# Will this change to a Trainium2 kernel pass its check?

The kernel runs 3 model parts in a row (falcon, hunyuan, whisper) on the 8 cores of one Trainium2 chip. It is written with Tile and Bass and kept as a source tree under src/, which a build step joins into one file. The check builds it, runs it in the instruction-level simulator with the race detector on, and compares the outputs with a reference. The source before the change passes.

## The change

~~~diff
--- a/src/common/arena.py
+++ b/src/common/arena.py
@@ -11,6 +11,7 @@
         return f"{name}_{self.serial}"
     def tile(self, name, shape, dtype, offset):
         assert offset + bytes_of(shape, dtype) <= END, (name, shape, offset)
+        print("TILE", self._name(name), shape, offset, bytes_of(shape, dtype))
         return self.sbuf.tile(list(shape), dtype, name=self._name(name), offset=offset)
     def bank(self, name, shape, dtype, bank):
         return self.psum.tile(list(shape), dtype, name=self._name(name), offset=BANK * bank)
--- a/src/common/layout.py
+++ b/src/common/layout.py
@@ -48,12 +48,13 @@
     xot=(1, 2), mxt=(3,), acc=(0, 1, 2),
     cacc=(0, 1), cs=(3, 4, 7, 3, 0, 1, 4, 7), css=(2,), ctp=(5,), cpv=(6,), m2t=(2,), coacc=(0, 1, 7),
     mean=(3,), var=(4,), gps=(5, 6, 5), bps=(7,), xps=(6, 7),
-    up=(0, 1, 2, 3, 4, 5), dn=(0, 1, 2, 3, 4, 5), sum=(0,),
+    up=(0, 1, 2, 3, 4, 5), dn=(0, 1, 2, 3, 4, 0, 1, 2, 3, 4, 0, 1, 2, 3, 4, 0, 1, 0),
 )
 WHISPER = dict(memT=R1, w_up=R0, w_down=R0 + 12800, w_coO=R0 + 25600, w_coC=R0 + 28160)
 WHISPER_EARLY = EARLY + [(R4 + 9280, R4 + 17856), (R1 + 25344, R3)]
-WHISPER_KEPT = [(R3, E2), (R1 + 15360, R1 + 16896), (R5, R5 + 11072), (R1 + 16896, R1 + 25344), (R0 + 29440, R5),
-                (R4, R4 + 9280), (R4 + 17856, R0), (R2, R2 + 16896), (R2 + 19712, R1)]
+WHISPER_BESIDE = [(R3, E2), (R1 + 15360, R1 + 16896), (R5, R5 + 11072), (R4 + 17856, R0), (R0 + 31744, R5)]
+WHISPER_BEHIND = [(R1 + 16896, R1 + 25344), (R0 + 29440, R0 + 31744), (R4, R4 + 9280), (R2, R2 + 16896), (R2 + 19712, R1)]
+WHISPER_KEPT = WHISPER_BESIDE + WHISPER_BEHIND
 WHISPER_BANKS = dict(
     lnA=(5,), hT=(7, 5), b_qkv=(2,), xres=(3,), qk=(6,), v=(7,),
     qkT=(5,), qkcT=(7,), s=(6, 5, 7), sPT=(6,), smix=(5,),
@@ -82,6 +83,9 @@
     ffn = _of(HUNYUAN, w_up=16896, part=8448, w_down=16896, gate=5632, hid=9216, t4=6336, xb=2112, u3=4608,
               recv=33792, cAll=16896, rall=3072, x2tok=2112)
     _apart("whisper's first weights beside hunyuan's ffn", ffn + HUNYUAN_KEPT + WHISPER_EARLY)
+    down = _of(HUNYUAN, part=8448, w_down=16896, hid=9216, t4=6336, recv=33792, x2tok=2112)
+    down += _of(WHISPER, memT=15360)
+    _apart("whisper's first stages beside hunyuan's down projection", down + HUNYUAN_KEPT + WHISPER_EARLY + WHISPER_BESIDE)
     late = _of(WHISPER, memT=15360, w_up=12800, w_down=12800, w_coO=2560, w_coC=1280)
     outg = (HUNYUAN["outg"], HUNYUAN["outg"] + 2816)
     _apart("whisper's x beside its own tiles", late + WHISPER_KEPT + WHISPER_EARLY + [outg])
--- a/src/hunyuan/ffn.py
+++ b/src/hunyuan/ffn.py
@@ -1,7 +1,8 @@
 from src.common.base import ALU, AXX, BF, ENG, F32, block
 from src.common.evacuate import ACT, copy, gelu, hi_lo
 from src.common.ordering import scoped
-from src.common.tensor import accumulate, chain
+from src.common.tensor import accumulate
+from src.common.topology import arms
 from src.hunyuan.config import D, HALF, HT, KT, NT, SL
 def alloc_ffn(k):
     k.hid = k.at("hid", [128, HT, NT, 128], BF)
@@ -38,7 +39,8 @@
     for kt in range(KT):
         for ht in range(HT):
             up_matmul(k, ups[ht], 0, ht, [kt])
-    meanwhile()
+        if kt in meanwhile:
+            meanwhile[kt]()
     for ht in range(HT):
         up_finish(k, ups[ht], 0, ht)
 @scoped
@@ -46,38 +48,45 @@
     up = k.bank("up", [128, 8, HALF], F32)
     up_matmul(k, up, 1, ht)
     up_finish(k, up, 1, ht)
-@scoped
-def down_matmul(k, tt):
-    nc = k.nc
-    part = k.part.next()
-    for c0, c1 in ((0, 512), (512, 1024), (1024, D)):
-        d = k.bank("dn", [128, 512], F32)
-        k.wdn.moving(nc, d[:, 0:c1 - c0], lambda ht: k.hid[:, ht, tt, :], slice(c0, c1))
-        copy(nc, ACT, part[:, c0:c1], d[:, 0:c1 - c0])
-    k.exchange.broadcast(k.recv[tt][:], part[:], alone=tt == NT - 1, rearrange="R p (S n) -> S p R n", sizes={"n": SL})
-@scoped
-def down_finish(k, tt, on_pe=False):
-    nc = k.nc
-    r, o = k.recv[tt], k.o.next()
-    if not on_pe:
-        t4 = k.t4.next()
-        nc.vector.tensor_tensor(t4[:], r[:, 0:4, :], r[:, 4:8, :], ALU.add)
-        nc.vector.tensor_tensor(t4[:, 0:2, :], t4[:, 0:2, :], t4[:, 2:4, :], ALU.add)
-        nc.vector.tensor_tensor(t4[:, 0, :], t4[:, 0, :], t4[:, 1, :], ALU.add)
-        total, t = t4[:, 0, :], t4[:, 1, :]
-    else:
-        ps, t = k.bank("sum", [128, SL], F32), k.t4.next()[:, 0, :]
-        chain(nc, ps[:], [(k.ident[:], r[:, i, :]) for i in range(8)])
-        total = ps[:]
-    nc.vector.tensor_tensor(t, total, k.gsl[:], ALU.mult)
-    nc.vector.tensor_tensor(o[:], t, k.x2tok[:, tt, :], ALU.add)
-    gather_rows(k, tt, o)
-def gather_rows(k, tt, o):
-    rows = k.outg[tt]
-    store = lambda: rows.store(k.nc.sync, k.out[block(tt), :])
-    if tt == 0:
-        rows.share(k.exchange, o[:])
-        store()
-    else:
-        rows.to_rank0(k.exchange, o[:], own=True, then=store, engines=(ENG.Pool, ENG.SP))
+class Down:
+    def __init__(self, k):
+        self.k, self.parts = k, {}
+        self.units = {f"D{tt}{c}": (lambda tt=tt, c=c: self.chunk(tt, c)) for tt in range(NT) for c in range(3)}
+    def chunk(self, tt, c):
+        k, nc = self.k, self.k.nc
+        if c == 0:
+            self.parts[tt] = k.part.next()
+        part, cols = self.parts[tt], slice(512 * c, min(512 * c + 512, D))
+        d = k.bank("dn", [128, 512], F32)[:, 0:cols.stop - cols.start]
+        k.wdn.moving(nc, d, lambda ht: k.hid[:, ht, tt, :], cols)
+        def out():
+            copy(nc, ACT, part[:, cols], d)
+            if cols.stop == D:
+                k.exchange.broadcast(k.recv[tt][:], part[:], rearrange="R p (S n) -> S p R n", sizes={"n": SL})
+        return out
+    def tile(self, tt):
+        with self.k.nc.named_scope(f"down_tile{tt}"):
+            for c in range(3):
+                self.chunk(tt, c)()
+    def finish(self, tt):
+        k, nc = self.k, self.k.nc
+        with nc.named_scope(f"down_finish{tt}"):
+            r, o, t4 = k.recv[tt], k.o.next(), k.t4.next()
+            nc.vector.tensor_tensor(t4[:], r[:, 0:4, :], r[:, 4:8, :], ALU.add)
+            nc.vector.tensor_tensor(t4[:, 0:2, :], t4[:, 0:2, :], t4[:, 2:4, :], ALU.add)
+            nc.vector.tensor_tensor(t4[:, 0, :], t4[:, 0, :], t4[:, 1, :], ALU.add)
+            nc.vector.tensor_tensor(t4[:, 1, :], t4[:, 0, :], k.gsl[:], ALU.mult)
+            nc.vector.tensor_tensor(o[:], t4[:, 1, :], k.x2tok[:, tt, :], ALU.add)
+            if tt == 0:
+                k.outg[tt].share(k.exchange, o[:])
+                k.outg[tt].store(nc.sync, k.out[block(tt), :])
+            else:
+                k.outg[tt].to_rank0(k.exchange, o[:], own=True)
+    def store(self, *tts):
+        k = self.k
+        with k.nc.named_scope("down_store"):
+            for _, rank in arms(k.tc, ENG.SP):
+                if rank == 0:
+                    for tt in tts:
+                        k.outg[tt].store(k.nc.sync, k.out[block(tt), :])
 
--- a/src/hunyuan/plan.py
+++ b/src/hunyuan/plan.py
@@ -10,7 +10,7 @@
     alloc_cross, co_part, cq_group, cq_norm, cross_scores, cross_turn, cross_values, plan_text, text_gain, text_kv,
     text_norm, text_share, text_turn, turn_mix2,
 )
-from src.hunyuan.ffn import alloc_ffn, down_finish, down_matmul, prepare_up, up_first, up_second
+from src.hunyuan.ffn import alloc_ffn, prepare_up, up_first, up_second
 from src.hunyuan.mod import mod_finish, mod_matvec, plan_wmod, silu_cond
 from src.hunyuan.norm2 import centre, deviation, gate_rows, own_gate, residual_rows, split_gate
 from src.hunyuan.oproj import load_own_rows, o_group, residual_base, square, turn_mix
@@ -150,7 +150,7 @@
     co_part(k, accs, 8, KT)
     mod_finish(k, k.m345[:, :, 2 * KT:3 * KT], k.modT[:, 3 * KT:4 * KT], k.vecT[:, 3 * KT:4 * KT])
     split_gate(k)
-def ffn(k, load_next):
+def ffn_up(k, load_next):
     nc = k.nc
     centre(k)
     for g in (0, 4, 8):
@@ -168,17 +168,11 @@
     prepare_up(k, 0, KT)
     own_gate(k)
     load_next()
-    up_first(k, lambda: residual_rows(k))
+    up_first(k, {4: lambda: residual_rows(k)})
+    for ht in range(HT):
+        up_second(k, ht)
+def down_tiles(k):
     k.recv = [k.at("recv", [128, 8, SL], BF, plus=2816 * i) for i in range(NT)]
     k.outg = [Rows(k.at("outg", [128, 8, SL], BF, plus=2816 * i)) for i in range(NT)]
-    k.exchange.open(Block([*k.recv, *k.outg], 12))
-    for ht in range(HT):
-        up_second(k, ht)
-    for tt in range(NT):
-        if tt >= 2:
-            down_finish(k, tt - 2)
-        down_matmul(k, tt)
-    warm_pe(k, 11, 7)
-    down_finish(k, 4)
-    down_finish(k, 5, on_pe=True)
+    return [*k.recv, *k.outg]
 
--- a/src/schedule.py
+++ b/src/schedule.py
@@ -1,7 +1,9 @@
+from src.common.exchange import Block
 from src.falcon import plan as falcon
 from src.falcon.context import Falcon
 from src.hunyuan import plan as hunyuan
 from src.hunyuan.context import Hunyuan
+from src.hunyuan.ffn import Down
 from src.whisper import plan as whisper
 from src.whisper.context import Whisper
 from src.whisper.loads import load_first as load_whisper
@@ -13,10 +15,13 @@
     hunyuan.to_self_attention(h)
     hunyuan.to_x1(h)
     hunyuan.to_x2(h)
-    hunyuan.ffn(h, load_next=lambda: load_whisper(w))
+    hunyuan.ffn_up(h, load_next=lambda: load_whisper(w))
+    tiles = [*hunyuan.down_tiles(h), *whisper.receive_tiles(w)]
+    program.exchange.open(Block(tiles, 12 + 20))
     whisper.take_rows(w, h.outg[0])
     whisper.start(w)
-    whisper.to_x1(w)
-    whisper.to_cross_mix(w)
+    down = Down(h)
+    whisper.to_x1(w, down)
+    whisper.to_cross_mix(w, down)
     whisper.to_output(w)
 
--- a/src/whisper/background.py
+++ b/src/whisper/background.py
@@ -5,7 +5,7 @@
 from src.whisper.config import HF, NF, NK
 from src.whisper.vectors import vector_units
 def background(k):
-    clash = lambda pending, name: pending[:1] == "T" and name[0] != "T" and pending[1] == name[1]
+    clash = lambda pending, name: pending[:1] == "T" and name[0] not in "TD" and pending[1] == name[1]
     return Background(k.stream, kv_units(k), clash, lambda: k.last)
 def kv_units(k):
     nc = k.nc
--- a/src/whisper/loads.py
+++ b/src/whisper/loads.py
@@ -22,10 +22,11 @@
     w_o = [Load(k.w_oO, [(k.w_oO[:, 0::2], wo[0:128]), (k.w_oO[:, 1::2], wo[192:320])])]
     w_o += [Load(k.w_oC, [(k.w_oC[:].rearrange("p q c -> p (q c)"), mid)])]
     w_qkv = [w.load(0) for w in k.w_qkv]
-    plan = [vectors(k), w_qkv, mem(0) + k.w_ck.loads(), mem(1, 2), w_o + mem(3)]
-    plan += [mem(4, 5) + k.w_cq.loads(), k.w_cv.loads()]
+    k.rest = [mem(3, 4), w_o + mem(5), k.w_cq.loads() + k.w_cv.loads()]
     k.first += [load.tile[:] for load in [*w_qkv, *k.w_ck.loads(), *k.w_cq.loads(), *k.w_cv.loads()]]
-    k.stream.section("whisper", plan)
+    k.stream.section("whisper", [vectors(k), w_qkv, mem(0) + k.w_ck.loads(), mem(1, 2)])
+def load_rest(k):
+    k.stream.section("whisper_rest", k.rest)
 def vectors(k):
     rows = [
         ("rowsA", D, ("g_a", "b_a")), ("rowsB", D, ("g_c", "b_c", "g_m", "b_m")),
--- a/src/whisper/plan.py
+++ b/src/whisper/plan.py
@@ -1,5 +1,4 @@
 from src.common.base import BF, F32, NC
-from src.common.exchange import Block
 from src.common.handover import Rows
 from src.whisper.background import background, swap_k, swap_v
 from src.whisper.config import CW, D, HF, NF, NK, T, TC
@@ -8,7 +7,7 @@
     co_projection, cross_mix, cross_norm, cross_out, cross_q, cross_q_tiles, cross_qc_tile, cross_scores,
     cross_softmax, cross_spread, cross_transpose, fold_cq, gather_cmix, spread_cq, swap_cq,
 )
-from src.whisper.loads import late_weights
+from src.whisper.loads import late_weights, load_rest
 from src.whisper.mlp import exchange_partials, final_residual, fold_up, gather_output, mlp, reduce_columns
 from src.whisper.project import o_projection, residual, residual_columns
 from src.whisper.self_attn import (
@@ -18,7 +17,7 @@
 from src.whisper.vectors import constants, feature_columns, late_constants, more_constants, qkv_bias, row_tables
 def take_rows(k, rows):
     k.x = rows.view(D, tokens=slice(0, T))
-def start(k):
+def receive_tiles(k):
     k.qkc_in = k.keep("qkc_in", [T, 2, 32], BF)
     k.cqc = k.keep("cqc", [T, 64], BF)
     k.MO = k.keep("MO", [128, NC, T], BF)
@@ -39,26 +38,36 @@
     shared = [
         k.qkc_in, k.cqc, k.MO, k.MC, k.X1, k.kx, k.kcr, k.vr, k.vo, k.CO, k.CM, k.X2, k.ST1, k.ST2, k.Y3, k.OUT,
     ]
+    k.first += [t[:] for t in shared if t is not k.OUT]
+    return shared
+def start(k):
     k.nc.scalar.preload_act_table_set("natural_log_exp_and_others")
     core_registers(k)
     constants(k)
-    k.exchange.open(Block(shared, 20))
-    k.first += [t[:] for t in shared if t is not k.OUT]
-def to_x1(k):
+def to_x1(k, down):
     k.bg = background(k)
+    k.bg.units.update(down.units)
     run, warm = k.bg.run, lambda n, bank=4: keep_warm(k, n, bank)
-    ln1_normalize(k)
+    down.tile(0)
+    down.tile(1)
     k.lnA, out = feature_columns(k, k.rowsA, "lnA", "lnA", F32)
     out()
-    warm(5)
+    qkv_bias(k)
+    down.finish(0)
+    load_rest(k)
+    down.tile(2)
+    down.finish(1)
+    more_constants(k)
+    down.tile(3)
+    ln1_normalize(k)
+    run("D40 D41")
     ln1_transpose(k)
-    warm(4)
-    qkv_bias(k)
+    run("D42")
     out = residual_columns(k)
     project_qkv(k, 0)
     project_qkv(k, 1)
     out()
-    more_constants(k)
+    down.finish(2)
     evacuate_qk(k)
     swap_c(k)
     project_qkv(k, 2)
@@ -67,36 +76,38 @@
     self_scores(k, 0)
     self_scores(k, 1)
     evacuate_v(k)
-    run("k_bias K00a K01a")
-    warm(2, 0)
+    run("k_bias K00a K01a D50")
     self_softmax(k, 0)
     self_softmax(k, 1)
     self_mix_transpose(k, (0, 1))
-    warm(1, 0)
     self_mix(k, (0, 1))
     gather_mixO(k)
-    run("K00b")
+    run("K00b D51")
     self_transposes_c(k)
     run("T10")
     self_scores(k, 2)
-    run("T11")
+    run("T11 D52")
     self_softmax(k, 2)
     run("K01b T20")
     self_mix_transpose(k, (2,))
-    warm(1)
     self_mix(k, (2,))
     gather_mixC(k)
     row_tables(k)
     late_constants(k)
     run("K10 K11 T21")
+    down.finish(3)
+    down.store(1, 2, 3)
     run("M0 own K20")
     k.res1 = residual(k, k.xb, 4, 0, "res1")
     o_projection(k, lambda: run("K21 T30"), lambda: run("T31"))
-def to_cross_mix(k):
+def to_cross_mix(k, down):
     bg, run, warm = k.bg, k.bg.run, lambda n, bank: keep_warm(k, n, bank)
     run("norms K30")
+    down.finish(4)
     run("T40 K31")
     fold_cq(k)
+    down.finish(5)
+    down.store(4, 5)
     bg.loads += late_weights(k)
     run("T41 M2")
     spread_cq(k)
~~~

## Review

The change moves hunyuan's down projection into whisper's first stages, so memory and banks of both kernels are now live together. The first question is which offsets, banks and kept ranges src/common/layout.py sets for both.

~~~text
$ cat -n src/common/layout.py | sed -n '1,80p'
1	KB = 1024
2	END = 207 * KB + 512
3	SHARED = (209920, END)
4	FALCON = dict(
5	    w_up0=0, w_up1=16 * KB,
6	    x_late=0,
7	    h_in=16 * KB,
8	    w_o=32 * KB,
9	    mix_in=48 * KB,
10	    outbuf=32 * KB,
11	    own=76 * KB,
12	    h2=64 * KB,
13	    x2=80 * KB,
14	    mix_src=88 * KB,
15	    x=92 * KB, xn=100 * KB, h=108 * KB, w_qkv=124 * KB, v=148 * KB, ka=153 * KB, qa=161 * KB, pt=169 * KB,
16	    mix=181 * KB, junk=182 * KB,
17	    w_up2=92 * KB, w_up3=108 * KB, w_down1=124 * KB, w_down2=140 * KB, recv=156 * KB, part=168 * KB,
18	    rest=181 * KB,
19	)
20	FALCON_KEPT = [(189 * KB, SHARED[0])]
21	FALCON_BANKS = dict(acc=(0, 1), s0=(2,), s1=(3,), st=(4,), pv=(6, 7))
22	R4 = 0
23	R0 = R4 + 24640
24	R5 = R0 + 32768
25	E1 = R5 + 13824
26	R2 = E1 + 21440
27	R1 = R2 + 34144
28	R3 = R1 + 30976
29	E2 = R3 + 16896
30	E3 = E2 + 23904
31	HUNYUAN = dict(
32	    wmod01=R2, bm01r=R2 + 11264, wqkv=R2 + 16896, bqkvr=R2 + 28512, cond=R2 + 29568, hrows=R2 + 29920,
33	    hT=R2, xh=R3, wmod2=R3 + 11264,
34	    w_o=R1, w_cq=R0, w_co=R2, qT=R4, kT=R4 + 3072, V=R4 + 6144, pt=R4 + 8288, mix=R4 + 22112,
35	    memx=R5, memT=R5 + 4096, wckv=R5 + 8192,
36	    wmod345=R0, p=R4, cpt=R4 + 4096, mix2=R4 + 7168, mix2T=R4 + 9984, q2=R4 + 12096, x2b=R4 + 13632, csq=R4 + 15744,
37	    qc=R5, cT=R5 + 3072, x2rows=R5 + 5184, rall=R5 + 8000, x2tok=R5 + 11072, cAll=R3,
38	    w_up=R1, part=R1 + 16896, w_down=R0, gate=R0 + 16896, hid=R0 + 22528,
39	    t4=R4, o=R4 + 5632, xb=R4 + 7168, u3=R4 + 17856, recv=R2, outg=R2 + 16896,
40	)
41	EARLY = [(E1, R2), (E2, E3)]
42	HUNYUAN_KEPT = [(E3, SHARED[0])]
43	HUNYUAN_BANKS = dict(
44	    condT=(5,), modps=(6, 7, 3), b01ps=(5,), bqkvps=(6,), turnh=(7,), turnv=(6,),
45	    tp=(0, 1, 2), qk=(3, 4), vv=(5, 6), tq=(7,),
46	    se=(0, 1, 2, 3, 4, 5, 0, 1, 2, 0, 1, 5), s=(0, 1), st=(2, 4), row=(7,), pv=(6,),
47	    ttp=(0, 1), kv=(4, 5), tkn=(6,),
48	    xot=(1, 2), mxt=(3,), acc=(0, 1, 2),
49	    cacc=(0, 1), cs=(3, 4, 7, 3, 0, 1, 4, 7), css=(2,), ctp=(5,), cpv=(6,), m2t=(2,), coacc=(0, 1, 7),
50	    mean=(3,), var=(4,), gps=(5, 6, 5), bps=(7,), xps=(6, 7),
51	    up=(0, 1, 2, 3, 4, 5), dn=(0, 1, 2, 3, 4, 5), sum=(0,),
52	)
53	WHISPER = dict(memT=R1, w_up=R0, w_down=R0 + 12800, w_coO=R0 + 25600, w_coC=R0 + 28160)
54	WHISPER_EARLY = EARLY + [(R4 + 9280, R4 + 17856), (R1 + 25344, R3)]
55	WHISPER_KEPT = [(R3, E2), (R1 + 15360, R1 + 16896), (R5, R5 + 11072), (R1 + 16896, R1 + 25344), (R0 + 29440, R5),
56	                (R4, R4 + 9280), (R4 + 17856, R0), (R2, R2 + 16896), (R2 + 19712, R1)]
57	WHISPER_BANKS = dict(
58	    lnA=(5,), hT=(7, 5), b_qkv=(2,), xres=(3,), qk=(6,), v=(7,),
59	    qkT=(5,), qkcT=(7,), s=(6, 5, 7), sPT=(6,), smix=(5,),
60	    memT=(0, 1), kv=(2, 3, 4), kv_late=(6, 7),
61	    x=(5, 6), gram=(7,),
62	    cqrows=(0,), cqgb=(5,), cq=(7,), cqT=(7,), cqcT=(5,),
63	    cs=(0, 3), PT=(0, 3, 1, 4), norm=(0,), co=(2,), coc=(5,),
64	    upgb=(4,), x2t=(7,), up=(0, 1, 2, 3, 4), dn=(7, 5, 0), ln3=(6,), red=(4,),
65	)
66	def _apart(what, spans):
67	    spans = sorted(spans)
68	    for (_, end), (start, _) in zip(spans, spans[1:]):
69	        assert end <= start, (what, end, start)
70	def _of(places, **sizes):
71	    return [(places[key], places[key] + size) for key, size in sizes.items()]
72	def check():
73	    for kept in (FALCON_KEPT, HUNYUAN_KEPT + EARLY, WHISPER_KEPT + WHISPER_EARLY):
74	        _apart("spans of a layer", kept + [SHARED])
75	    down = _of(FALCON, w_up0=32 * KB, outbuf=32 * KB, h2=12 * KB, own=3 * KB, x2=8 * KB, w_down1=32 * KB,
76	               recv=24 * KB, rest=8 * KB)
77	    first = _of(HUNYUAN, wmod01=11264, bm01r=5632, wqkv=11616, bqkvr=1056, cond=352, hrows=192)
78	    _apart("hunyuan's first weights beside falcon's down phase", down + FALCON_KEPT + first)
79	    x = [(FALCON["outbuf"], FALCON["outbuf"] + 24 * KB)]
80	    norm = _of(HUNYUAN, hT=16896, xh=11264, wmod2=5632, w_o=30976, memx=13824, qT=8288)
~~~

The lines give w_down at R0, part at R1+16896, t4 at R4, o at R4+5632, x2tok at R5+11072, recv at R2 and outg at R2+16896; WHISPER_BEHIND lists spans covering part, t4, o and recv. The arena places each tile. The question is how keep picks a span out of the listed order, and how tiles of both kernels share one pool.

~~~text
$ cat -n src/common/arena.py | sed -n '1,80p'
1	from src.common.base import bytes_of
2	from src.common.layout import END
3	BANK = 2048
4	class Arena:
5	    def __init__(self, tc, stack):
6	        self.sbuf = stack.enter_context(tc.sbuf_pool(name="arena", bufs=1))
7	        self.psum = stack.enter_context(tc.psum_pool(name="banks", bufs=1))
8	        self.serial = 0
9	    def _name(self, name):
10	        self.serial += 1
11	        return f"{name}_{self.serial}"
12	    def tile(self, name, shape, dtype, offset):
13	        assert offset + bytes_of(shape, dtype) <= END, (name, shape, offset)
14	        return self.sbuf.tile(list(shape), dtype, name=self._name(name), offset=offset)
15	    def bank(self, name, shape, dtype, bank):
16	        return self.psum.tile(list(shape), dtype, name=self._name(name), offset=BANK * bank)
17	class Frame:
18	    def __init__(self, arena, spans):
19	        self.arena, self.spans = arena, [list(span) for span in spans]
20	    def take(self, size):
21	        for span in self.spans:
22	            if span[0] + size <= span[1]:
23	                span[0] += size
24	                return span[0] - size
25	        raise MemoryError(f"{size} bytes, left: {self.spans}")
26	    def tile(self, name, shape, dtype):
27	        return self.arena.tile(name, shape, dtype, self.take(bytes_of(shape, dtype)))
28	class Ring:
29	    def __init__(self, arena, name, shape, dtype, offset=0, n=1, banks=None):
30	        self.arena, self.name, self.shape, self.dtype = arena, name, shape, dtype
31	        self.offset, self.banks, self.turn = offset, banks, 0
32	        self.n = n if banks is None else len(banks)
33	    def next(self):
34	        k, self.turn = self.turn % self.n, self.turn + 1
35	        if self.banks is not None:
36	            return self.arena.bank(self.name, self.shape, self.dtype, self.banks[k])
37	        return self.arena.tile(self.name, self.shape, self.dtype, self.offset + k * bytes_of(self.shape, self.dtype))
38	class Memory:
39	    def __init__(self, arena, places, kept, banks, **frames):
40	        self.arena, self.places, self.banks = arena, places, banks
41	        self.kept = Frame(arena, kept)
42	        self.frames = {name: Frame(arena, spans) for name, spans in frames.items()}
43	        self.taken = dict.fromkeys(banks, 0)
44	    def at(self, key, shape, dtype, name=None, plus=0):
45	        return self.arena.tile(name or key, shape, dtype, self.places[key] + plus)
46	    def keep(self, name, shape, dtype, frame=None):
47	        return self.frame(frame).tile(name, shape, dtype)
48	    def frame(self, name):
49	        return self.kept if name is None else self.frames[name]
50	    def ring(self, key, shape, dtype, n=1, frame=None):
51	        if key in self.banks:
52	            return Ring(self.arena, key, shape, dtype, banks=self.banks[key])
53	        if key in self.places:
54	            return Ring(self.arena, key, shape, dtype, self.places[key], n)
55	        return Ring(self.arena, key, shape, dtype, self.frame(frame).take(n * bytes_of(shape, dtype)), n)
56	    def bank(self, key, shape, dtype, at=None, name=None):
57	        if at is None:
58	            banks = self.banks[key]
59	            at = banks[self.taken[key] % len(banks)]
60	            self.taken[key] += 1
61	        return self.arena.bank(name or key, shape, dtype, at)
~~~

The arena takes kept tiles first-fit in span order, and Ring and bank cycle by index. The hazards are: kept whisper tiles landing on part, t4, o, recv or hid while hunyuan still uses them; recv at R2 beside kept spans; dn banks 0 to 4 against whisper's banks; and receive counts 12 plus 20. The question is how the present ffn file allocates part, t4 and o.

~~~text
$ cat -n src/hunyuan/ffn.py | sed -n '1,50p'
1	from src.common.base import ALU, AXX, BF, ENG, F32, block
2	from src.common.evacuate import ACT, copy, gelu, hi_lo
3	from src.common.ordering import scoped
4	from src.common.tensor import accumulate, chain
5	from src.hunyuan.config import D, HALF, HT, KT, NT, SL
6	def alloc_ffn(k):
7	    k.hid = k.at("hid", [128, HT, NT, 128], BF)
8	    k.part = k.ring("part", [128, D], BF, 3)
9	    k.u3 = k.ring("u3", [128, 8, HALF], F32, 3)
10	    k.t4 = k.ring("t4", [128, 4, SL], F32, 2)
11	    k.o = k.ring("o", [128, SL], BF, 2)
12	@scoped
13	def prepare_up(k, k0, k1):
14	    nc = k.nc
15	    if k0 == 0:
16	        s3 = k.s3 = k.keep("s3", [128, KT, 2], BF)
17	        hi_lo(nc, s3[:, :, 0], s3[:, :, 1], k.modT[:, KT:2 * KT])
18	        k.bps = k.bank("bps", [128, HT, 2], F32)
19	        k.bup = k.keep("bup", [128, HT])
20	    for kt in range(k0, k1):
21	        w, s, last = k.wup.row(kt), k.s3[:, kt, :], kt == KT - 1
22	        accumulate(nc, [(k.bps[:, ht, :], w[:, block(ht)], s, ht == 0 and kt == 0, last) for ht in range(HT)])
23	        nc.vector.tensor_scalar(k.wup.row(kt), k.wup.row(kt), k.modT[:, 2 * KT + kt:2 * KT + kt + 1], None, ALU.mult)
24	    if k1 == KT:
25	        nc.vector.tensor_reduce(k.bup[:], k.bps[:], AXX, ALU.add)
26	        nc.vector.tensor_tensor(k.bup[:], k.bup[:], k.vecT[:, k.vcol["b_up"]:k.vcol["b_up"] + HT], ALU.add)
27	def up_matmul(k, up, hf, ht, kts=None):
28	    k.wup.stationary(k.nc, up[:], lambda kt: k.cAll[hf][:, :, kt, :], block(ht), kts)
29	def up_finish(k, up, hf, ht):
30	    nc = k.nc
31	    u = k.u3.next()
32	    nc.vector.tensor_tensor(u[:], up[:], k.rall[:, :, HALF * hf:HALF * hf + HALF], ALU.mult)
33	    dst = k.hid[:, ht, 3 * hf:3 * hf + 3, :].rearrange("p i (r j) -> p r i j", r=8)
34	    gelu(nc, dst, u[:].rearrange("p r (i j) -> p r i j", j=16), k.bup[:, ht:ht + 1])
35	@scoped
36	def up_first(k, meanwhile):
37	    ups = [k.bank("up", [128, 8, HALF], F32) for ht in range(HT)]
38	    for kt in range(KT):
39	        for ht in range(HT):
40	            up_matmul(k, ups[ht], 0, ht, [kt])
41	    meanwhile()
42	    for ht in range(HT):
43	        up_finish(k, ups[ht], 0, ht)
44	@scoped
45	def up_second(k, ht):
46	    up = k.bank("up", [128, 8, HALF], F32)
47	    up_matmul(k, up, 1, ht)
48	    up_finish(k, up, 1, ht)
49	@scoped
50	def down_matmul(k, tt):
~~~

The ffn lines gave rings of part 3, t4 2 and o 2. The question is in which order whisper's start allocates tiles and its stages run beside the moved down chunks.

~~~text
$ cat -n src/whisper/plan.py | sed -n '1,80p'
1	from src.common.base import BF, F32, NC
2	from src.common.exchange import Block
3	from src.common.handover import Rows
4	from src.whisper.background import background, swap_k, swap_v
5	from src.whisper.config import CW, D, HF, NF, NK, T, TC
6	from src.whisper.context import core_registers, keep_warm
7	from src.whisper.cross_attn import (
8	    co_projection, cross_mix, cross_norm, cross_out, cross_q, cross_q_tiles, cross_qc_tile, cross_scores,
9	    cross_softmax, cross_spread, cross_transpose, fold_cq, gather_cmix, spread_cq, swap_cq,
10	)
11	from src.whisper.loads import late_weights
12	from src.whisper.mlp import exchange_partials, final_residual, fold_up, gather_output, mlp, reduce_columns
13	from src.whisper.project import o_projection, residual, residual_columns
14	from src.whisper.self_attn import (
15	    gather_mixC, gather_mixO, evacuate_qk, evacuate_v, ln1_normalize, ln1_transpose, project_qkv, self_mix,
16	    self_mix_transpose, self_scores, self_softmax, self_transposes, self_transposes_c, swap_c,
17	)
18	from src.whisper.vectors import constants, feature_columns, late_constants, more_constants, qkv_bias, row_tables
19	def take_rows(k, rows):
20	    k.x = rows.view(D, tokens=slice(0, T))
21	def start(k):
22	    k.qkc_in = k.keep("qkc_in", [T, 2, 32], BF)
23	    k.cqc = k.keep("cqc", [T, 64], BF)
24	    k.MO = k.keep("MO", [128, NC, T], BF)
25	    k.MC = k.keep("MC", [128, 2, T], BF)
26	    k.X1 = k.keep("X1", [128, NK, T], BF)
27	    k.kx = k.keep("kx", [128, HF], BF)
28	    k.kco = k.keep("kco", [128, HF], BF)
29	    k.kcr = k.keep("kcr", [128, HF], BF)
30	    k.vr = k.keep("vr", [128, NF, 192], BF)
31	    k.vo = k.keep("vo", [128, NF, 128], BF)
32	    k.CO = k.keep("CO", [128, NC, T], BF)
33	    k.CM = k.keep("CM", [64, NC, TC], BF)
34	    k.X2 = k.keep("X2", [128, NK, T], BF)
35	    k.ST1 = k.keep("ST1", [T, NC, 2])
36	    k.ST2 = k.keep("ST2", [T, NC, 2])
37	    k.Y3 = k.keep("Y3", [128, NK * T], BF)
38	    k.OUT = Rows(k.keep("OUT", [T, NC, CW], BF))
39	    shared = [
40	        k.qkc_in, k.cqc, k.MO, k.MC, k.X1, k.kx, k.kcr, k.vr, k.vo, k.CO, k.CM, k.X2, k.ST1, k.ST2, k.Y3, k.OUT,
41	    ]
42	    k.nc.scalar.preload_act_table_set("natural_log_exp_and_others")
43	    core_registers(k)
44	    constants(k)
45	    k.exchange.open(Block(shared, 20))
46	    k.first += [t[:] for t in shared if t is not k.OUT]
47	def to_x1(k):
48	    k.bg = background(k)
49	    run, warm = k.bg.run, lambda n, bank=4: keep_warm(k, n, bank)
50	    ln1_normalize(k)
51	    k.lnA, out = feature_columns(k, k.rowsA, "lnA", "lnA", F32)
52	    out()
53	    warm(5)
54	    ln1_transpose(k)
55	    warm(4)
56	    qkv_bias(k)
57	    out = residual_columns(k)
58	    project_qkv(k, 0)
59	    project_qkv(k, 1)
60	    out()
61	    more_constants(k)
62	    evacuate_qk(k)
63	    swap_c(k)
64	    project_qkv(k, 2)
65	    self_transposes(k)
66	    run("T00 T01")
67	    self_scores(k, 0)
68	    self_scores(k, 1)
69	    evacuate_v(k)
70	    run("k_bias K00a K01a")
71	    warm(2, 0)
72	    self_softmax(k, 0)
73	    self_softmax(k, 1)
74	    self_mix_transpose(k, (0, 1))
75	    warm(1, 0)
76	    self_mix(k, (0, 1))
77	    gather_mixO(k)
78	    run("K00b")
79	    self_transposes_c(k)
80	    run("T10")
~~~

Whisper start gave sixteen shared tiles plus kco in first-fit order. The question is how the receive block, the semaphore counts and the alone option of a broadcast work in the exchange.

~~~text
$ cat -n src/common/exchange.py | sed -n '1,80p'
1	from concourse import bass
2	from contextlib import ExitStack
3	from typing import NamedTuple, Sequence
4	from src.common.base import CHIP, NC
5	from src.common.topology import address_of, arms, mask_of, reaching
6	class Block(NamedTuple):
7	    tiles: list
8	    slots: int
9	class Move(NamedTuple):
10	    lanes: Sequence
11	    pieces: list
12	    @staticmethod
13	    def of(lanes, src, to):
14	        return Move(lanes, [(src, to)])
15	def arrivals(plan, rank):
16	    moves = [move for sender in range(NC) for move in plan(sender)]
17	    return sum(len(m.lanes) for m in moves if any(to == rank for _, dsts in m.pieces for to, _ in dsts))
18	class Group:
19	    def __init__(self, slot):
20	        self.slot, self.due, self.sources = slot, dict.fromkeys(range(NC), 0), {r: [] for r in range(NC)}
21	    def sent(self, rank, count, aps):
22	        self.due[rank] += count
23	        self.sources[rank] += aps
24	class Exchange:
25	    def __init__(self, tc, stack):
26	        self.tc, self.nc = tc, tc.nc
27	        self.cc = self.block = None
28	        stack.push(self._leave)
29	    def _leave(self, failed, *_):
30	        if failed is None:
31	            self.close()
32	    def open(self, block):
33	        self.close()
34	        self.block = ExitStack()
35	        opened = self.tc.collective(replica_groups=CHIP, sems=block.slots, shared_outs=[t[:] for t in block.tiles])
36	        self.cc = self.block.enter_context(opened)
37	        self.slots, self.groups = list(self.cc.sems), {}
38	    def close(self):
39	        if self.block is not None:
40	            for name in self.groups:
41	                self.settle(name)
42	            self.block.close()
43	        self.block = None
44	    def slot(self):
45	        return self.slots.pop(0)
46	    def _group(self, name):
47	        if name is None:
48	            return None, {}
49	        if name not in self.groups:
50	            self.groups[name] = Group(self.slot())
51	        return self.groups[name], dict(local_sem=self.groups[name].slot)
52	    def broadcast(self, out, src, group=None, alone=False, **pattern):
53	        slot = self.slot()
54	        group, local = self._group(group)
55	        count = self.cc.remote_dma_broadcast_einops(out, src, remote_sem=slot, **pattern, **local)
56	        for rank in range(NC) if group else ():
57	            group.sent(rank, self.nc.gpsimd.remote_dma_broadcast_local_sem_inc, [src])
58	        self.cc.wait_inc(slot, count, acquire=[out], block_collective=alone)
59	    def send(self, slot, plan, group=None, then=None, engines=()):
60	        group, local = self._group(group)
61	        seen = set()
62	        for arm, rank in arms(self.tc, *engines):
63	            taken, moves, sources = 0, [], []
64	            for lanes, pieces in plan(rank):
65	                mask = mask_of(lanes)
66	                assert not mask & taken, (rank, lanes)
67	                taken |= mask
68	                aimed = []
69	                for src, dsts in pieces:
70	                    to = [(dst, address_of(arm, core, lanes)) for core, dst in dsts]
71	                    aimed.append(([src], [bass.Dst(dst, rid=pa.rid, pnc=pa.pnc, write_sem=slot.sem) for dst, pa in to]))
72	                    sources.append(src)
73	                if len(aimed) == 1:
74	                    moves.append(bass.RemoteDMATransfer(dma_engine_mask=mask, srcs=aimed[0][0], dsts=aimed[0][1]))
75	                else:
76	                    how = dict(pieces=aimed, alu_op=bass.HOSTGEN_ALU_COPY)
77	                    moves.append(bass.RemoteDMATransfer(dma_engine_mask=mask, **how))
78	            if moves:
79	                self.cc.remote_dma_fused(moves, **local)
80	            if rank not in seen and group:
~~~

Slots are popped one per broadcast, deliver, to_rank0 or group, and every tile of the block is a shared output from opening; alone=True passes block_collective. The hazard on kept spans needs the widths. The question is which constants src/whisper/config.py, src/hunyuan/config.py and src/common/base.py set.

~~~text
$ grep -rnE '^[A-Z][A-Za-z0-9_, ]* = ' src
src/main.py:7:SPECS = (("falcon", spec_falcon), ("hunyuan", spec_hunyuan), ("whisper", spec_whisper))
src/hunyuan/config.py:2:T, D, H, E = 768, 1408, 16, 88
src/hunyuan/config.py:3:KT = D // 128
src/hunyuan/config.py:4:NT = T // 128
src/hunyuan/config.py:5:M_TXT, D_TXT = 256, 1024
src/hunyuan/config.py:6:HID = 6144 // 8
src/hunyuan/config.py:7:HT = HID // 128
src/hunyuan/config.py:8:SL = D // 8
src/hunyuan/config.py:9:OWN = T // 8
src/hunyuan/config.py:10:HALF = OWN // 2
src/hunyuan/config.py:11:SCALE = 0.106600358
src/hunyuan/config.py:12:EPS = 1e-6
src/whisper/config.py:2:T = 96
src/whisper/config.py:3:D = 1280
src/whisper/config.py:4:NK = 10
src/whisper/config.py:5:CW = 160
src/whisper/config.py:6:HF = 768
src/whisper/config.py:7:NF = 6
src/whisper/config.py:8:UP = 640
src/whisper/config.py:9:NM = 5
src/whisper/config.py:10:EPS = 1e-5
src/whisper/config.py:11:SCALE = 0.125
src/whisper/config.py:12:NA, NB, TC = 60, 36, 48
src/common/evacuate.py:2:ACT, DVE = "act", "dve"
src/common/base.py:2:BF, F32 = mybir.dt.bfloat16, mybir.dt.float32
src/common/base.py:3:ALU, ACTF, ENG = mybir.AluOpType, mybir.ActivationFunctionType, mybir.EngineType
src/common/base.py:4:AXX = mybir.AxisListType.X
src/common/base.py:5:P = 128
src/common/base.py:6:NC = 8
src/common/base.py:7:CHIP = [list(range(NC))]
src/common/base.py:8:MASKED = -(2.0**100)
src/common/base.py:9:EVERY = ("core_a", "core_b", "hbm")
src/common/base.py:10:DIE = ("core_b", "hbm")
src/common/base.py:11:PAIRS = ("core_a", "core_b")
src/common/arena.py:3:BANK = 2048
src/common/stream.py:3:RING = 24
src/common/layout.py:1:KB = 1024
src/common/layout.py:2:END = 207 * KB + 512
src/common/layout.py:3:SHARED = (209920, END)
src/common/layout.py:4:FALCON = dict(
(80 lines in all)
~~~

The hazard on banks and background order is open. The question is which units Background gets, with which deferred evacuations and which clash rule.

~~~text
$ cat -n src/whisper/background.py | sed -n '1,80p'
1	from src.common.base import ALU, BF, F32, block
2	from src.common.evacuate import ACT, DVE, copy, shift
3	from src.common.planner import Background
4	from src.common.tensor import turn
5	from src.whisper.config import HF, NF, NK
6	from src.whisper.vectors import vector_units
7	def background(k):
8	    clash = lambda pending, name: pending[:1] == "T" and name[0] != "T" and pending[1] == name[1]
9	    return Background(k.stream, kv_units(k), clash, lambda: k.last)
10	def kv_units(k):
11	    nc = k.nc
12	    k.memT = k.at("memT", [128, NK, HF], BF)
13	    k.kn = k.keep("kn", [128, 2 * HF], BF)
14	    k.vn = k.keep("vn", [128, NF, 320], BF)
15	    k.b_ckf = k.keep("b_ckf", [128, 3])
16	    k.kv = "kv"
17	    def transpose(f, half):
18	        def unit():
19	            pt = k.bank("memT", [128, 5, 128], BF)
20	            k.last = turn(nc, [(pt[:, a, :], k.mem[f][:, 5 * half + a :: NK]) for a in range(5)], k.ident)
21	            dst = k.memT[:, 5 * half : 5 * half + 5, block(f)]
22	            return lambda: copy(nc, (DVE, ACT)[half], dst, pt[:])
23	        return unit
24	    def k_heads(f, n):
25	        cell = {}
26	        dst, bias = k.kn[:, block(NF * n + f)], k.b_ckf[:, n : n + 1]
27	        cols = slice(192 * n, 192 * n + 128)
28	        def multiply(half):
29	            of_mem = lambda a: k.memT[:, a, block(f)]
30	            k.last = k.w_ck.stationary(nc, cell["ps"][:], of_mem, cols, range(5 * half, 5 * half + 5))
31	        def first():
32	            cell["ps"] = k.bank(k.kv, [128, 128], F32)
33	            multiply(0)
34	        def second():
35	            multiply(1)
36	            ps = cell["ps"]
37	            return lambda: shift(nc, (DVE, ACT)[n], dst, ps[:], bias)
38	        def whole():
39	            first()
40	            return second()
41	        return first, second, whole
42	    def k_middle(f):
43	        def unit():
44	            ps = k.bank(k.kv, [128, 128], F32)
45	            for a in range(NK):
46	                for b in range(2):
47	                    nc.tensor.matmul(
48	                        ps[64 * b : 64 * b + 64, :], lhsT=k.w_ck.row(a)[:, 128:192], rhs=k.memT[:, a, block(f + b)],
49	                        start=a == 0, stop=a == NK - 1,
50	                    )
51	            def out():
52	                for b in range(2):
53	                    half = slice(64 * b, 64 * b + 64)
54	                    shift(nc, ACT, k.kco[0:64, block(f + b)], ps[half, :], k.b_ckf[half, 2:3])
55	            return out
56	        return unit
57	    def v_block(f):
58	        cell = {}
59	        def first():
60	            cell["ps"] = ps = k.bank(k.kv, [128, 320], F32)
61	            k.last = k.w_cv.moving(nc, ps[:], lambda a: k.memT[:, a, block(f)], ts=range(0, 5))
62	        def second():
63	            ps = cell["ps"]
64	            k.last = k.w_cv.moving(nc, ps[:], lambda a: k.memT[:, a, block(f)], ts=range(5, NK))
65	            return lambda: nc.vector.tensor_tensor(out=k.vn[:, f, :], in0=ps[:], in1=k.b_cvb[:], op=ALU.add)
66	        return [first, second]
67	    k_bias, norms, own, v_bias = vector_units(k)
68	    units = dict(k_bias=k_bias, norms=norms, own=own, v_bias=v_bias)
69	    for f in range(NF):
70	        v = v_block(f)
71	        for n in range(2):
72	            units[f"T{f}{n}"] = transpose(f, n)
73	            for part, unit in zip(("a", "b", ""), k_heads(f, n)):
74	                units[f"K{f}{n}{part}"] = unit
75	            units[f"V{f}{n}"] = v[n]
76	        if f % 2 == 0:
77	            units[f"M{f}"] = k_middle(f)
78	    return units
79	def swap_k(k, lo, hi):
80	    at = block(lo, hi - lo)
~~~

The background units now include D names, whose returned out function broadcasts the part tile after the last chunk. Background is not defined here; background.py line 3 imports it from src/common/planner.py. The question is when that deferred out runs, and what Background does with a pending out.

~~~text
$ cat -n src/common/planner.py | sed -n '100,179p'
100	            o.last = emit()
101	            if o.pace:
102	                wait_for(self.tc, o.last, o.pace.last, "pacing")
103	            for opener, tag in o.closes:
104	                assert (opener, tag) in held, f"planner: {o.name} closes {opener.name}, which holds no bank"
105	                self.slots[tag][held.pop((opener, tag))] = o.end + SEM_US
106	            for u in users.get(o, ()):
107	                waits[u] -= 1
108	                if not waits[u]:
109	                    del waits[u]
110	                    avail.append(u)
111	        assert not waits, "planner: unreachable ops, such as " + next(iter(waits)).name
112	def in_order(words, jobs):
113	    for word in words.split():
114	        jobs[word[0]](*map(int, word[1:]))
115	class Background:
116	    def __init__(self, stream, units, clash, mark):
117	        self.stream, self.units, self.clash, self.mark = stream, units, clash, mark
118	        self.evacuate, self.pending = None, ""
119	        self.loads = []
120	    def run(self, names, load=True):
121	        for name in names.split():
122	            assert not self.clash(self.pending, name), (self.pending, name)
123	            after = self.units.pop(name)()
124	            self.settle()
125	            self.evacuate, self.pending = after, name
126	            if self.loads and load:
127	                self.stream.behind([self.loads.pop(0)], self.mark())
128	    def settle(self):
129	        if self.evacuate:
130	            self.evacuate()
131	        self.evacuate, self.pending = None, ""
~~~

Background.run runs the next unit before it evacuates the pending one. With memT (0,1), kv (2,3,4) and the dn order, pending D50 holds bank 0 while K00b needs no new bank, D51 takes 1, T10 takes 0, T11 takes 1 and D52 takes 0, so no pending bank is retaken there. The kept-span hazard needs self_attn as well, since its tiles are taken between the down chunks. The question is the list of keep and bank calls in self_attn.py.

~~~text
$ grep -rnE '(keep|ahead|ring|bank)\(|^def ' src/whisper/self_attn.py
8:def ln1_normalize(k):
10:    st = RowStats.on(k.keep("ln1_st", [T, 21]), 3)
14:    k.xn = k.keep("xn", [T, D], BF)
17:def ln1_transpose(k):
19:    k.hT = k.keep("hT", [128, NK, T], BF)
21:        bank = k.bank("hT", [128, len(tiles), T], BF)
25:def project_qkv(k, n):
28:        k.qk_ps = k.bank("qk", [T, 2, CW], F32)
29:        k.v_ps = k.bank("v", [T, CW], F32)
32:def evacuate_qk(k):
33:    k.qk = k.keep("qk", [T, 2, CW], BF)
35:def evacuate_v(k):
36:    k.v = k.keep("v", [T, CW], BF)
38:def swap_c(k):
43:def self_transposes(k):
45:    pt = k.bank("qkT", [128, 2, T], BF)
46:    k.qkT = k.keep("qkT", [128, 2, T], BF)
49:def self_transposes_c(k):
51:    ptc = k.bank("qkcT", [64, 2, T], BF)
52:    k.qkcT = k.keep("qkcT", [64, 2, T], BF)
56:def self_scores(k, h):
59:        k.s_ps = [k.bank("s", [T, T], F32) for _ in range(2)]
60:        k.s_mx = k.keep("s_mx", [T, 3])
61:        k.s_nm = k.keep("s_nm", [T, 3])
62:        k.s_sum = k.keep("s_sum", [T, 3])
63:        k.s_rl = k.keep("s_rl", [T, 3])
64:        k.sP = k.keep("sP", [T, 3, T], BF)
66:        k.s_ps.append(k.bank("s", [T, T], F32))
77:def self_softmax(k, h):
85:def self_mix_transpose(k, heads):
89:    pp = k.bank("sPT", [T, n, T], BF)
90:    k.sPT = k.keep("sPT" + tag, [T, n, T], BF)
93:def self_mix(k, heads):
96:        mo = k.bank("smix", [128, 2, T], F32)
101:        k.mixO = k.keep("mixO", [128, T], BF)
105:        mc = k.bank("smix", [32, T], F32)
107:        k.mixC = k.keep("mixC", [32, T], BF)
109:def gather_mixO(k):
111:def gather_mixC(k):
~~~

Start tiles fill R3 to E2 exactly: 128+128+1536+384+1920+3*1536+2304+1536+1536+768+1920+64+64 is 16896. The later tiles decide whether BEHIND at part's address opens early. The question is vectors.py's widths and order.

~~~text
$ cat -n src/whisper/vectors.py | sed -n '8,87p'
8	    nc = k.nc
9	    k.zeros, k.ones = k.consts.zeros(nc.vector), k.consts.ones(nc.vector)
10	    k.mask = k.keep("mask", [T, T], BF)
11	    nc.gpsimd.memset(k.mask[:], 0.0)
12	    causal_mask(nc, k.mask[:])
13	    k.second = k.keep("second", [1, 2], BF)
14	    nc.vector.memset(k.second[:, 0:1], 0.0)
15	    nc.vector.memset(k.second[:, 1:2], 1.0)
16	    k.eps = k.consts.eps(EPS, nc.vector)
17	    k.QA, k.QB, k.QC = (k.keep(n, [128, 120], BF) for n in ("QA", "QB", "QC"))
18	    for t in (k.QA, k.QB, k.QC):
19	        nc.vector.memset(t[:], 0.0)
20	def more_constants(k):
21	    nc = k.nc
22	    k.identf = k.keep("identf", [128, 128])
23	    nc.vector.tensor_copy(k.identf[:], k.ident[:])
24	    k.every16 = k.keep("every16", [128, 16], BF)
25	    with nc.allow_low_precision("sums of one 1 and zeros"):
26	        nc.vector.tensor_reduce(
27	            out=k.every16[:], in_=k.ident[:].rearrange("p (r s) -> p s r", s=16), axis=AXX, op=ALU.add
28	        )
29	def late_constants(k):
30	    k.minus_half = k.consts.minus_half(k.nc.gpsimd)
31	    for t in (k.kco, k.kcr):
32	        k.nc.gpsimd.memset(t[64:128, :], 0.0)
33	    k.mark["cleared"] = k.nc.gpsimd.memset(k.OUT[:], 0.0)
34	def row_tables(k):
35	    nc = k.nc
36	    k.sel = k.keep("sel", [120, 2, 128], BF)
37	    k.tok = k.keep("tok", [120, 2, T], BF)
38	    k.tokC = k.keep("tokC", [120, TC], BF)
39	    nc.gpsimd.memset(k.sel[:], 1.0)
40	    nc.gpsimd.memset(k.tok[:], 0.0)
41	    nc.gpsimd.memset(k.tokC[:], 0.0)
42	    def select(ap, op, fill, base, mult, step):
43	        n = ap.shape[1]
44	        nc.gpsimd.affine_select(
45	            out=ap, in_=ap, compare_op=op, fill=fill, base=base, pattern=[[step, n]], channel_multiplier=mult
46	        )
47	    for j, n in enumerate((NA, NB)):
48	        select(k.sel[:, j, 0:64], ALU.is_ge, 0.0, n - 1, -1, 0)
49	        select(k.sel[:, j, 64:128], ALU.is_ge, 0.0, -n, 1, 0)
50	        cols = k.tok[:, j, 0:NA] if j == 0 else k.tok[:, j, NA:T]
51	        select(cols, ALU.not_equal, 1.0, 0, 1, -1)
52	        select(cols, ALU.not_equal, 1.0, -n, 1, -1)
53	    select(k.tokC[:], ALU.not_equal, 1.0, -2 * NB, 1, -1)
54	def qkv_bias(k):
55	    nc = k.nc
56	    ps = k.bank("b_qkv", [T, 3, CW], F32)
57	    spread_row(nc, ps[:], k.ones, k.b_qkv[:].rearrange("p (n c) -> p n c", n=3))
58	    k.b_qkvb = k.keep("b_qkv_bc", [T, 3, CW], BF)
59	    copy(nc, ACT, k.b_qkvb[:], ps[:])
60	def feature_columns(k, rows, name, key, dtype):
61	    nc = k.nc
62	    n = rows.shape[0]
63	    ps = k.bank(key, [128, NK, n], F32)
64	    for a in range(NK):
65	        nc.tensor.matmul(ps[:, a, :], lhsT=rows[:, a::NK], rhs=k.ident[:n, :n], start=True, stop=True)
66	    cols = k.keep(name, [128, NK, n], dtype)
67	    return cols, lambda: copy(nc, DVE, cols[:], ps[:])
68	def own_columns(k, m):
69	    return bass.ds(k.col0 + m, CW // 2, 2)
70	def vector_units(k):
71	    nc = k.nc
72	    def k_bias():
73	        ps = k.bank(k.kv, [128, 3], F32)
74	        for n in range(2):
75	            to_column(nc, ps[:, n : n + 1], k.b_ck[:, 192 * n : 192 * n + 128], k.ones)
76	        for lo in (0, 64):
77	            to_column(nc, ps[lo : lo + 64, 2:3], k.b_ck[:, 128:192], k.ones)
78	        return lambda: copy(nc, DVE, k.b_ckf[:], ps[:])
79	    def norms():
80	        k.lnB, out = feature_columns(k, k.rowsB, "lnB", k.kv, BF)
81	        return out
82	    def own():
83	        ps = k.bank(k.kv, [80, 2, 7], F32)
84	        for m in range(2):
85	            nc.tensor.matmul(
86	                ps[:, m, 0:4], lhsT=k.rowsB[:, own_columns(k, m)], rhs=k.ident[:4, :4], start=True, stop=True
87	            )
~~~

The question is which tiles residual_columns and its out take, in which order and with which banks.

~~~text
$ cat -n src/whisper/project.py | sed -n '1,50p'
1	from src.common.base import ALU, AXX, BF, F32, NC
2	from src.common.evacuate import DVE, copy, scale, shift
3	from src.common.norms import rsqrt_act
4	from src.common.tensor import accumulate, turn
5	from src.whisper.config import D, EPS, T
6	from src.whisper.vectors import own_columns
7	def residual_columns(k):
8	    nc = k.nc
9	    pt = k.bank("xres", [80, 2, T], BF)
10	    turn(nc, [(pt[:, m, :], k.x[:, own_columns(k, m)]) for m in range(2)], k.ident)
11	    k.xb = k.keep("xb", [80, 2, T])
12	    return lambda: copy(nc, DVE, k.xb[:], pt[:])
13	def residual(k, res, bias, gain, name, more=None):
14	    nc = k.nc
15	    scaled = k.keep(name + "_g", [80, 2, T])
16	    own = lambda m, i: k.own[:, m, i : i + 1]
17	    for m in range(2):
18	        shift(nc, DVE, res[:, m, :], res[:, m, :], own(m, bias))
19	        scale(nc, DVE, scaled[:, m, :], res[:, m, :], own(m, gain))
20	    final = res
21	    if more is not None:
22	        final = k.keep(name + "_f", [80, 2, T])
23	        for m in range(2):
24	            shift(nc, DVE, final[:, m, :], res[:, m, :], own(m, more))
25	    return res, scaled, k.own[:, :, gain], final
26	def o_projection(k, waiting, meanwhile):
27	    tiles = [(k.w_oO[:, r, :], k.MO[:, r, :]) for r in range(NC)]
28	    tiles += [(k.w_oC[:, q, :], k.MC[:, q, :]) for q in range(2)]
29	    k.x1f = project_columns(k, tiles, NC, k.res1, "x1", k.X1, k.ST1, waiting, meanwhile)
30	def project_columns(k, tiles, split, res, name, X, ST, waiting, meanwhile):
31	    nc = k.nc
32	    full_res, scaled, gain, final_res = res
33	    yps = [k.bank("x", [80, T], F32) for m in range(2)]
34	    half = k.keep(name + "h", [80, 2, T], BF)
35	    order = [(m, n) for m in range(2) for n in range(split)]
36	    order += [(m, n) for m in range(2) for n in range(split, len(tiles))]
37	    for m, n in order:
38	        if (m, n) == (0, split):
39	            waiting()
40	        w, act = tiles[n]
41	        nc.tensor.matmul(yps[m][:], lhsT=w[:, m::2], rhs=act, start=n == 0, stop=n == len(tiles) - 1)
42	    for m in range(2):
43	        nc.vector.scalar_tensor_tensor(
44	            out=half[:, m, :], in0=yps[m][:], scalar=gain[:, m : m + 1], in1=scaled[:, m, :],
45	            op0=ALU.mult, op1=ALU.add,
46	        )
47	    gather_x(k, half, X)
48	    raw = k.keep(name + "r", [80, 2, T], BF)
49	    for m in range(2):
50	        nc.vector.tensor_tensor(out=raw[:, m, :], in0=yps[m][:], in1=full_res[:, m, :], op=ALU.add)
~~~

The first-fit walk needs the rounding rule. The question is how bytes_of in src/common/base.py counts and rounds a tile's bytes.

~~~text
$ cat -n src/common/base.py | sed -n '10,40p'
10	DIE = ("core_b", "hbm")
11	PAIRS = ("core_a", "core_b")
12	def block(i, n=1):
13	    return slice(P * i, P * (i + n))
14	def bytes_of(shape, dtype):
15	    size = 2 if dtype == BF else 4
16	    for n in shape[1:]:
17	        size *= n
18	    return -(-size // 32) * 32
~~~

Base.py rounds to 32 bytes and the walk stays clear: qk opens BEHIND at R1+16896 inside the first part slot, whose last user is tile 3; sel starts at 2688 and touches tile 4's slot after D42. Memory is thus likely ordered. Whether 32 slots in one collective meet a limit stays open and is weighed as likely harmless. The question is how the check of the changed kernel comes out.

## Verdict

1. The change spreads hunyuan's down projection over whisper's first stages, and opens one collective with 12 + 20 slots.
2. Memory: before, start ran after the last down tile. Now kept tiles are taken beside it. Start's tiles up to ST2 fill R3 to E2 exactly (16896). By arena.py first fit and 32-byte rounding, qk is the first tile found at R1+16896, part's first slot, last used by tile 3, whose broadcast precedes it. The walk reaches 2688 at sel, which overlaps tile 4's slot after D42's out. The t4, o and recv spans are likely not reached before finish(5); not every later keep was read.
3. Banks: Background.run evacuates after the next unit. D50, D51, D52 take banks 0, 1, 0; K00b opens none, T10 and T11 take 0 and 1, K01b has 4. D40 to D42 take 2, 3, 4, apart from lnA 5, hT 7 and 5. No pending bank is retaken in this order.
4. Counts: each broadcast pops its own slot, so no other increment of this block meets its wait.
5. Open: the loss of alone=True, and the limit on 32 slots. Both are weighed as likely harmless.
6. The heaviest risk, kept tiles over part, comes out ordered on the walk above.

Forecast: passes.

## The check

~~~text
tile_stack_falcon_hunyuan_whisper.py: 50 modules, 3420 lines
Relative error of output 0 in the simulator: 4.741e-03
Relative error of output 1 in the simulator: 5.486e-03
Relative error of output 2 in the simulator: 7.072e-03
1 passed
~~~

## What the pass rests on

The check printed 1 passed, with relative errors of at most 7.072e-03 on the three outputs. The choice under test is D52's bank 0 in the dn order of src/common/layout.py, against T11's pending bank 1. The question is how the check ends when D52 takes bank 1 instead.

The last entry of dn in src/common/layout.py gives D52 bank 0. Background.run calls the next unit before it evacuates the pending one, so when D52 starts, the PSUM tile of T11 in bank 1 still awaits its copy to memT, while T10's in bank 0 is already copied. With bank 1 instead, D52 opens a tile over T11's before that copy is emitted. The copy should then read a bank that is now another tensor's, or Tile's scheduler should find the two waiting on each other.

~~~diff
--- a/src/common/layout.py
+++ b/src/common/layout.py
@@ -48,7 +48,7 @@
     xot=(1, 2), mxt=(3,), acc=(0, 1, 2),
     cacc=(0, 1), cs=(3, 4, 7, 3, 0, 1, 4, 7), css=(2,), ctp=(5,), cpv=(6,), m2t=(2,), coacc=(0, 1, 7),
     mean=(3,), var=(4,), gps=(5, 6, 5), bps=(7,), xps=(6, 7),
-    up=(0, 1, 2, 3, 4, 5), dn=(0, 1, 2, 3, 4, 0, 1, 2, 3, 4, 0, 1, 2, 3, 4, 0, 1, 0),
+    up=(0, 1, 2, 3, 4, 5), dn=(0, 1, 2, 3, 4, 0, 1, 2, 3, 4, 0, 1, 2, 3, 4, 0, 1, 1),
 )
 WHISPER = dict(memT=R1, w_up=R0, w_down=R0 + 12800, w_coO=R0 + 25600, w_coC=R0 + 28160)
 WHISPER_EARLY = EARLY + [(R4 + 9280, R4 + 17856), (R1 + 25344, R3)]
~~~

The build likely stops with a scheduler deadlock: D52's matmul waits for the slot of T11's tile, whose copy is traced behind it. If the build passes, the copy likely reads another tensor's bytes.

~~~text
tile_stack_falcon_hunyuan_whisper.py: 50 modules, 3420 lines
Relative error of output 0 in the simulator: 4.741e-03
Relative error of output 1 in the simulator: 5.486e-03
Relative error of output 2 in the simulator: 7.072e-03
1 passed
~~~

The forecast failed: the check printed 1 passed with D52 in bank 1, so the choice of bank 0 over bank 1 for D52 carries no safety here; Tile's scheduler likely places T11's copy ahead of D52's matmul. The span order of WHISPER_KEPT is tried next. The question is how the check ends when BEHIND comes before BESIDE.

WHISPER_KEPT in src/common/layout.py lists the BESIDE spans first, so first fit puts the shared tiles of receive_tiles off part, hid, t4 and recv. With BEHIND first, qkc_in, cqc and MO land at R1+16896 before tile 0 calls part.next. The down projection then has to wait for the last use of whisper's tiles, which need x out of outg[0], which needs that same down projection. Opening the block would also wait for reads of hid under kcr. Tile's scheduler should find that cycle.

~~~diff
--- a/src/common/layout.py
+++ b/src/common/layout.py
@@ -54,7 +54,7 @@
 WHISPER_EARLY = EARLY + [(R4 + 9280, R4 + 17856), (R1 + 25344, R3)]
 WHISPER_BESIDE = [(R3, E2), (R1 + 15360, R1 + 16896), (R5, R5 + 11072), (R4 + 17856, R0), (R0 + 31744, R5)]
 WHISPER_BEHIND = [(R1 + 16896, R1 + 25344), (R0 + 29440, R0 + 31744), (R4, R4 + 9280), (R2, R2 + 16896), (R2 + 19712, R1)]
-WHISPER_KEPT = WHISPER_BESIDE + WHISPER_BEHIND
+WHISPER_KEPT = WHISPER_BEHIND + WHISPER_BESIDE
 WHISPER_BANKS = dict(
     lnA=(5,), hT=(7, 5), b_qkv=(2,), xres=(3,), qk=(6,), v=(7,),
     qkT=(5,), qkcT=(7,), s=(6, 5, 7), sPT=(6,), smix=(5,),
~~~

The build should stop with a deadlock from Tile's scheduler that names a tile slot, likely that of part or of one of the shared whisper tiles, before the eight cores run.

~~~text
tile_stack_falcon_hunyuan_whisper.py: 50 modules, 3420 lines
E   concourse.bass_interp.DeadlockException: Deadlock detected!
E   Tile kcr_1167_15767 (needed by I-15777, InstRemoteDMABroadcastHostgenTriggerAnt from src/common/exchange.py:36) is waiting for a slot of tag 'offset=54080 bytes=1536 bufs=1 align_bytes=32' of pool 'arena' (bufs=1); live tiles on the bytes of that tag's free slots: hid_1030_15393.
E   Tile OUT_1185_15776 (needed by I-15777, InstRemoteDMABroadcastHostgenTriggerAnt from src/common/exchange.py:36) is waiting for a slot of tag 'offset=92672 bytes=2560 bufs=1 align_bytes=32' of pool 'arena' (bufs=1); live tiles on the bytes of that tag's free slots: recv_1129_15748.
E   Tile QA_1195_17078 (needed by I-17081, InstMemset from src/whisper/vectors.py:19) is waiting for a slot of tag 'offset=55616 bytes=256 bufs=1 align_bytes=32' of pool 'arena' (bufs=1); live tiles on the bytes of that tag's free slots: hid_1030_15393.
E   Tile dn_1217_17134 (needed by I-17135, InstMatmult from src/common/tensor.py:3) is waiting for a slot of tag 'offset=0 bytes=2048 bufs=1 align_bytes=32' of pool 'banks' (bufs=1); all of that tag's slots are held by dn_1210_17090.
E   If the tiles on a line above must be live at the same time, raise bufs= for their tag or give some of them another tag.
E   If tiles on the same bytes must be live at the same time, give one of them other bytes, for example with offset= or a larger ring window.
Core 0 deadlocked waiting for tile slot kcr_1167_15767 (space=SB, bytes=196608, tag=Some("offset=54080 bytes=1536 bufs=1 align_bytes=32_arena_95")) in I-15777
Core 0 deadlocked waiting for tile slot OUT_1185_15776 (space=SB, bytes=327680, tag=Some("offset=92672 bytes=2560 bufs=1 align_bytes=32_arena_95")) in I-15777
Core 0 deadlocked waiting for tile slot QA_1195_17078 (space=SB, bytes=32768, tag=Some("offset=55616 bytes=256 bufs=1 align_bytes=32_arena_95")) in I-17081
Core 0 deadlocked waiting for tile slot dn_1217_17134 (space=PSUM, bytes=262144, tag=Some("offset=0 bytes=2048 bufs=1 align_bytes=32_banks_98")) in I-17135
(cores stuck: [0]; every core's waits and its program are in check.log)
1 failed
~~~

## Why

The change passes with WHISPER_KEPT in src/common/layout.py listing BESIDE before BEHIND: first fit in src/common/arena.py then keeps the tiles of receive_tiles off hid and recv. With the order reversed, Tile's scheduler deadlocked at the build: the opening in exchange.py:36 needed kcr, on bytes held by hid, which down chunks traced later still read, and OUT, on bytes held by recv, a tile of the same block. The runs do not isolate the lost alone=True or the 32 slots. The first try slipped in taking Background.run's trace order for a hazard: with D52 in bank 1 beside T11's pending copy, the check passed with the same printed errors. In these runs, shared tiles held when placed off hid and recv, and failed when placed on their bytes ahead of hid's last reads and beside recv in one block.

Read before the verdict: src/common/layout.py:1-80, src/common/arena.py:1-80, src/hunyuan/ffn.py:1-50, src/whisper/plan.py:1-80, src/common/exchange.py:1-80, src/whisper/background.py:1-80, src/common/planner.py:100-179, src/whisper/vectors.py:8-87, src/whisper/project.py:1-50, src/common/base.py:10-40.
